# Will this change to a Trainium2 kernel pass its check?

The kernel runs 3 model parts in a row (falcon3, mt5d, qwen306) on the 8 cores of one Trainium2 chip. It is written with Tile and Bass and kept as a source tree under src/, which a build step joins into one file. The check builds it, runs it in the instruction-level simulator with the race detector on, and compares the outputs with a reference. The source before the change passes.

## The change

~~~diff
--- a/src/common/softmax.py
+++ b/src/common/softmax.py
@@ -12,6 +12,14 @@
     if other is not None:
         k.V.wait(k.V.up(k.dve.tensor_tensor(total, total, other, ALU.add)))
     return k.V.up(k.dve.reciprocal(total, total))
+def spread(k, out, sums, rows):
+    for i, r in enumerate(sums):
+        mm = k.pe.matmul(out, r.to_broadcast([128, out.shape[0]]), k.c.ident_f[:, rows], start=i == 0, stop=i == len(sums) - 1, skip_group_check=True)
+    return mm
+def over(k, out, product, sums, inverses, full, total):
+    k.V.wait(total)
+    k.V.wait(k.V.up(k.dve.reciprocal(inverses, sums)), full)
+    return k.V.up(k.dve.tensor_tensor(out, product, inverses, ALU.mult))
 def divide(k, rows, inverses, after, line=None):
     line = line or k.V
     line.wait(after)
--- a/src/mt5d/attention.py
+++ b/src/mt5d/attention.py
@@ -3,14 +3,18 @@
 from src.common.kernel import X
 from src.mt5d import qkv
 from src.mt5d.config import GROUPS, SCALE
+def masked(k):
+    p = k.m
+    for g in range(3):
+        k.pe.matmul(k.bank[3 + g][:, 0:192], k.c.ident[:], p.mask[g][:], start=True, stop=True)
 def scores(k, g):
     p = k.m
     b = k.bank[3 + g]
     k.P.wait(p.qk_in)
     for head, token, n, row in GROUPS[g]:
         half = slice(64 * head, 64 * head + 64)
-        k.pe.matmul(b[row:row + n, 0:192], p.qk[half, 0, token:token + n], p.qk[half, 1, :], start=True, stop=True)
-    return k.P.up(k.pe.matmul(b[:, 0:192], k.c.ident[:], p.mask[g][:], start=False, stop=True, skip_group_check=True))
+        mm = k.pe.matmul(b[row:row + n, 0:192], p.qk[half, 0, token:token + n], p.qk[half, 1, :], start=False, stop=True, skip_group_check=True)
+    return k.P.up(mm)
 def exps(k, g, full):
     p = k.m
     rows = k.bank[3 + g][:, 0:192]
@@ -24,26 +28,39 @@
     k.P.wait(rows)
     for u in range(2):
         full = k.pe.transpose(b[0:96, 128 * u:128 * u + 128], p.p[g][:, 96 * u:96 * u + 96], k.c.ident[:])
-    line, copy = (k.A, k.act.copy) if g == 1 else (k.V, k.dve.tensor_copy)
-    line.wait(k.P.up(full))
-    return line.up(copy(p.pT[g][:], b[0:96, 0:256].rearrange("p (u n) -> p u n", u=2)))
+    return moved(k, p.pT[g], k.P.up(full), b[0:96, 0:256].rearrange("p (u n) -> p u n", u=2), 1 if g == 2 else 2)
+def moved(k, out, full, src, split):
+    marks = []
+    for line, copy, tiles in ((k.V, k.dve.tensor_copy, slice(0, split)), (k.A, k.act.copy, slice(split, src.shape[1]))):
+        if tiles.start < tiles.stop:
+            line.wait(full)
+            marks.append(line.up(copy(out[:, tiles, :], src[:, tiles, :])))
+    return marks
+def spread(k, g, sums, bank):
+    for head, token, n, row in GROUPS[g]:
+        mm = softmax.spread(k, k.bank[bank][64 * head:64 * head + 64, token:token + n], sums, slice(row, row + n))
+    return k.P.up(mm)
+def weighed(k, g, v, pT, bank, turns):
+    k.P.wait(*turns)
+    for head, token, n, row in GROUPS[g]:
+        last = pT.shape[1] - 1
+        for t in range(last + 1):
+            mm = k.pe.matmul(k.bank[bank][64 * head:64 * head + 64, token:token + n], v[:, t, 64 * head:64 * head + 64],
+                             pT[:, t, row:row + n], start=t == 0, stop=t == last, skip_group_check=True)
+    return k.P.up(mm)
 def run(k):
     p = k.m
     qkv.run(k)
+    masked(k)
     full = [scores(k, g) for g in range(3)]
     done = [exps(k, g, full[g]) for g in range(3)]
     qkv.turn_v(k)
-    total = softmax.inverse(k, p.small[:, 3:6], done[2])
-    rows = [softmax.divide(k, p.p[g][:], p.small[:, 3 + g:4 + g], total, k.A if g == 1 else None) for g in range(3)]
-    turns = [turned(k, g, rows[g]) for g in range(3)]
-    b = k.bank[7]
+    turns = []
+    for g in range(3):
+        turns.append(turned(k, g, done[g]))
+        total = spread(k, g, [p.small[:, 3 + g:4 + g]], 3)
     k.P.wait(p.v_in)
     for g in range(3):
-        k.P.wait(turns[g])
-        for head, token, n, row in GROUPS[g]:
-            for u in range(2):
-                mm = k.pe.matmul(b[64 * head:64 * head + 64, token:token + n], p.v[:, u, 64 * head:64 * head + 64],
-                                 p.pT[g][:, u, row:row + n], start=u == 0, stop=u == 1, skip_group_check=True)
-    k.V.wait(k.P.up(mm))
-    p.mix_in = k.V.up(k.dve.tensor_copy(p.mix[:], b[:, 0:192]))
+        mm = weighed(k, g, p.v, p.pT[g], 7, turns[g])
+    p.mix_in = softmax.over(k, p.mix[:], k.bank[7][:, 0:192], k.bank[3][:, 0:192], p.inv[:], mm, total)
 
--- a/src/mt5d/cross.py
+++ b/src/mt5d/cross.py
@@ -1,7 +1,7 @@
 from src.common import softmax
 from src.common.arena import BF16
 from src.common.kernel import X
-from src.mt5d import memory, qkv
+from src.mt5d import attention, memory, qkv
 from src.mt5d.config import GROUPS, SCALE
 def scores(k, g):
     p = k.m
@@ -26,27 +26,24 @@
     k.P.wait(rows)
     for t in range(5):
         full = k.pe.transpose(b[:, 128 * t:128 * t + 128], p.cp[g][:, 128 * t:128 * t + 128], k.c.ident[:])
-    line, copy = (k.A, k.act.copy) if g == 1 else (k.V, k.dve.tensor_copy)
-    line.wait(k.P.up(full))
-    return line.up(copy(p.cpT[g][:], b[:, 0:640].rearrange("p (t n) -> p t n", t=5)))
+    return attention.moved(k, p.cpT[g], k.P.up(full), b[:, 0:640].rearrange("p (t n) -> p t n", t=5), 2 if g == 2 else 5)
 def run(k):
     p = k.m
     k.P.wait(*p.w_in["wcq"])
-    p.qk_in = qkv.factored(k, p.qk[:, 0:1, :], k.bank[6], 1, qkv.product(k, p.wcq, k.bank[6]))
+    q = qkv.product(k, p.wcq, k.bank[6])
+    memory.values(k, 7, 0, 4)
+    p.qk_in = qkv.factored(k, p.qk[:, 0:1, :], k.bank[6], 1, q)
+    memory.take_values(k, 7, 0, 4, k.V, k.dve.tensor_copy)
     full = [scores(k, g) for g in range(3)]
+    memory.values(k, 6, 4, 5)
+    memory.take_values(k, 6, 4, 5, k.A, k.act.copy)
     done = [exps(k, g, full[g]) for g in range(3)]
-    memory.values(k, (6, 7), k.V, k.dve.tensor_copy)
-    total = softmax.inverse(k, p.small[:, 6:9], done[2], p.small[:, 9:12])
-    rows = [softmax.divide(k, p.cp[g][:], p.small[:, 6 + g:7 + g], total, k.A if g == 1 else None) for g in range(3)]
-    turns = [turned(k, g, rows[g]) for g in range(3)]
-    b = k.bank[3]
-    k.P.wait(p.cv_in)
+    turns = []
     for g in range(3):
-        k.P.wait(turns[g])
-        for head, token, n, row in GROUPS[g]:
-            for t in range(5):
-                mm = k.pe.matmul(b[64 * head:64 * head + 64, token:token + n], p.cv[:, t, 64 * head:64 * head + 64],
-                                 p.cpT[g][:, t, row:row + n], start=t == 0, stop=t == 4, skip_group_check=True)
-    k.V.wait(k.P.up(mm))
-    p.mix_in = k.V.up(k.dve.tensor_copy(p.mix[:], b[:, 0:192]))
+        turns.append(turned(k, g, done[g]))
+        total = attention.spread(k, g, [p.small[:, i + g:i + g + 1] for i in (6, 9)], 3)
+    k.P.wait(*p.cv_in)
+    for g in range(3):
+        mm = attention.weighed(k, g, p.cv, p.cpT[g], 7, turns[g])
+    p.mix_in = softmax.over(k, p.mix[:], k.bank[7][:, 0:192], k.bank[3][:, 0:192], p.inv[:], mm, total)
 
--- a/src/mt5d/memory.py
+++ b/src/mt5d/memory.py
@@ -19,15 +19,16 @@
             mm = k.pe.matmul(b[:, 0:hi - lo], p.wck[:, j, :], p.memT[:, j, lo:hi], start=j == 0, stop=j == 5)
         line.wait(k.P.up(mm))
         line.up(copy(p.ck[:, lo:hi], b[:, 0:hi - lo]))
-def values(k, banks, line, copy):
+def values(k, bank, lo, hi):
+    p, b = k.m, k.bank[bank]
+    k.P.wait(*p.memT_in, *p.w_in["wcv"], *p.cv_in)
+    for t in range(lo, hi):
+        for j in range(6):
+            mm = k.pe.matmul(b[:, 128 * (t - lo):128 * (t - lo) + 128], p.memT[:, j, 128 * t:128 * t + 128], p.wcv[:, j, :],
+                             start=t == lo and j == 0, stop=j == 5, skip_group_check=True)
+    p.cv_full = k.P.up(mm)
+def take_values(k, bank, lo, hi, line, copy):
     p = k.m
-    k.P.wait(*p.memT_in, *p.w_in["wcv"])
-    for bank, lo, hi in ((banks[0], 0, 4), (banks[1], 4, 5)):
-        b = k.bank[bank]
-        for t in range(lo, hi):
-            for j in range(6):
-                mm = k.pe.matmul(b[:, 128 * (t - lo):128 * (t - lo) + 128], p.memT[:, j, 128 * t:128 * t + 128], p.wcv[:, j, :],
-                                 start=t == lo and j == 0, stop=j == 5, skip_group_check=True)
-        line.wait(k.P.up(mm))
-        p.cv_in = line.up(copy(p.cv[:, lo:hi, :], b[:, 0:128 * (hi - lo)].rearrange("p (t n) -> p t n", n=128)))
+    line.wait(p.cv_full)
+    p.cv_in.append(line.up(copy(p.cv[:, lo:hi, :], k.bank[bank][:, 0:128 * (hi - lo)].rearrange("p (t n) -> p t n", n=128))))
 
--- a/src/mt5d/plan.py
+++ b/src/mt5d/plan.py
@@ -37,6 +37,8 @@
         self.small = S.take("m_small", [128, 16], F32, live)
         self.qk = S.take("m_qk", [128, 2, 192], BF16, live)
         self.mix = S.take("m_mix", [128, 192], BF16, live)
+        self.inv = S.take("m_inv", [128, 192], F32, live)
+        self.cv_in = []
         S = a.region("S", 13, 8)
         self.vT = S.take("m_vT", [128, 192], BF16, (M_QKV, M_SELF))
         self.v = S.take("m_v", [96, 2, 128], BF16, (M_QKV, M_SELF))
~~~

## Review

Which files make up src/, and where do the mt5d and common pieces that the change touches lie?

~~~text
$ wc -l src/*
    1 src/NAME
  206 src/build.py
   42 src/common/arena.py
   95 src/common/consts.py
   38 src/common/exchange.py
   24 src/common/kernel.py
   74 src/common/lines.py
   43 src/common/norms.py
   15 src/common/products.py
   18 src/common/shards.py
   20 src/common/softmax.py
    4 src/common/stages.py
   35 src/common/stream.py
    3 src/common/tokens.py
    5 src/common/warm.py
   48 src/falcon3/attention.py
    6 src/falcon3/config.py
   43 src/falcon3/down.py
   71 src/falcon3/ffn.py
  120 src/falcon3/front.py
   49 src/falcon3/load.py
   58 src/falcon3/plan.py
   31 src/falcon3/reduce.py
   45 src/falcon3/wo.py
    6 src/main.py
   48 src/mt5d/attention.py
    7 src/mt5d/config.py
   51 src/mt5d/cross.py
   43 src/mt5d/ffn.py
   30 src/mt5d/load.py
   32 src/mt5d/memory.py
   27 src/mt5d/out.py
   48 src/mt5d/plan.py
   38 src/mt5d/qkv.py
   19 src/mt5d/reduce.py
   52 src/qwen306/attention.py
   17 src/qwen306/cache.py
    5 src/qwen306/config.py
   40 src/qwen306/ffn.py
   24 src/qwen306/load.py
   46 src/qwen306/plan.py
   62 src/qwen306/qkv.py
  201 src/schedule.py
 1890 total
~~~

The listing puts the semaphore helpers in src/common/lines.py with 74 lines. How do up and wait on a line count, and does wait accept lists and marks from several lines?

~~~text
$ cat -n src/common/lines.py | sed -n '1,74p'
1	class Counter:
2	    def __init__(self, k, name):
3	        self.k, self.sem, self.n, self.base, self.clocks = k, k.tc.alloc_semaphore(name), 0, 0, {}
4	        k.counters.append(self)
5	    def up(self, ins, by=1, line=None):
6	        ins.then_inc(self.sem, by)
7	        self.n += by
8	        self.clocks[self.n] = dict(line.seen)
9	        return self, self.n
10	def implies(mark, other):
11	    (who, n), (c, m) = mark, other
12	    return n >= m if who is c else who.clocks[n].get(c, 0) >= m
13	class Line(Counter):
14	    def __init__(self, k, eng, name):
15	        super().__init__(k, name)
16	        self.eng, self.seen, self.name, self.open = eng, {}, name, set()
17	    def up(self, ins):
18	        mark = super().up(ins, 1, self)
19	        for touched in self.open:
20	            self.k.section.touch(mark, *touched)
21	        self.open = set()
22	        return mark
23	    def wait(self, *marks):
24	        for m in marks:
25	            if m is None:
26	                continue
27	            who, n = m
28	            if n > who.base and n > self.seen.get(who, 0):
29	                self.eng.wait_ge(who.sem, n - who.base)
30	                for c, v in (*who.clocks[n].items(), (who, n)):
31	                    self.seen[c] = max(v, self.seen.get(c, 0))
32	class Engine:
33	    def __init__(self, line):
34	        self.line = line
35	    def __getattr__(self, name):
36	        method, line = getattr(self.line.eng, name), self.line
37	        def call(*args, **kw):
38	            named = (("out" if i == 0 else "", a) for i, a in enumerate(args))
39	            for key, a in (*named, *kw.items()):
40	                if hasattr(a, "tensor"):
41	                    line.open.add((a.tensor.name, key in ("out", "accum_out")))
42	            return method(*args, **kw)
43	        return call
44	class Section:
45	    def __init__(self, k):
46	        self.k, self.done, self.last = k, {}, {}
47	    def __enter__(self):
48	        for c in self.k.counters:
49	            c.base = c.n
50	        self.body = self.k.tc.tile_critical(done=self.done)
51	        self.body.__enter__()
52	        self.k.section = self
53	        return self
54	    def touch(self, mark, name, writes):
55	        who, n = mark
56	        self.last.setdefault((name, writes), {})[who] = n
57	    def marks(self, name):
58	        found = dict(self.last.get((name, True), {}))
59	        if not (found and name in self.k.arena.constants):
60	            for who, n in self.last.get((name, False), {}).items():
61	                found[who] = max(n, found.get(who, 0))
62	        found = list(found.items())
63	        return [m for m in found if not any(implies(o, m) for o in found if o is not m)]
64	    def __exit__(self, *exc):
65	        if exc[0] is None:
66	            for c in self.k.counters:
67	                if c.n > c.base:
68	                    self.done[c.sem, c.n - c.base] = []
69	                assert not getattr(c, "open", None), f"{c.name}: no mark behind the uses of {c.open}"
70	            for name in dict.fromkeys(name for name, _ in self.last):
71	                for who, n in self.marks(name):
72	                    self.done.setdefault((who.sem, n - who.base), []).append(self.k.arena.tensors[name][:])
73	        self.k.section = None
74	        return self.body.__exit__(*exc)
~~~

The listing puts src/mt5d/attention.py at 48 lines. What do exps and turned do in the old source, and on which engines and banks?

~~~text
$ cat -n src/mt5d/attention.py | sed -n '1,48p'
1	from src.common import softmax
2	from src.common.arena import BF16
3	from src.common.kernel import X
4	from src.mt5d import qkv
5	from src.mt5d.config import GROUPS, SCALE
6	def scores(k, g):
7	    p = k.m
8	    b = k.bank[3 + g]
9	    k.P.wait(p.qk_in)
10	    for head, token, n, row in GROUPS[g]:
11	        half = slice(64 * head, 64 * head + 64)
12	        k.pe.matmul(b[row:row + n, 0:192], p.qk[half, 0, token:token + n], p.qk[half, 1, :], start=True, stop=True)
13	    return k.P.up(k.pe.matmul(b[:, 0:192], k.c.ident[:], p.mask[g][:], start=False, stop=True, skip_group_check=True))
14	def exps(k, g, full):
15	    p = k.m
16	    rows = k.bank[3 + g][:, 0:192]
17	    m, r = p.small[:, g:g + 1], p.small[:, 3 + g:4 + g]
18	    k.V.wait(full)
19	    ready = softmax.shift(k, m, SCALE, k.V.up(k.dve.reduce_max(m, rows, X)))
20	    return softmax.exps(k, p.p[g][:], rows, m, SCALE, r, ready)
21	def turned(k, g, rows):
22	    p = k.m
23	    b = k.bank[g].bitcast(BF16)
24	    k.P.wait(rows)
25	    for u in range(2):
26	        full = k.pe.transpose(b[0:96, 128 * u:128 * u + 128], p.p[g][:, 96 * u:96 * u + 96], k.c.ident[:])
27	    line, copy = (k.A, k.act.copy) if g == 1 else (k.V, k.dve.tensor_copy)
28	    line.wait(k.P.up(full))
29	    return line.up(copy(p.pT[g][:], b[0:96, 0:256].rearrange("p (u n) -> p u n", u=2)))
30	def run(k):
31	    p = k.m
32	    qkv.run(k)
33	    full = [scores(k, g) for g in range(3)]
34	    done = [exps(k, g, full[g]) for g in range(3)]
35	    qkv.turn_v(k)
36	    total = softmax.inverse(k, p.small[:, 3:6], done[2])
37	    rows = [softmax.divide(k, p.p[g][:], p.small[:, 3 + g:4 + g], total, k.A if g == 1 else None) for g in range(3)]
38	    turns = [turned(k, g, rows[g]) for g in range(3)]
39	    b = k.bank[7]
40	    k.P.wait(p.v_in)
41	    for g in range(3):
42	        k.P.wait(turns[g])
43	        for head, token, n, row in GROUPS[g]:
44	            for u in range(2):
45	                mm = k.pe.matmul(b[64 * head:64 * head + 64, token:token + n], p.v[:, u, 64 * head:64 * head + 64],
46	                                 p.pT[g][:, u, row:row + n], start=u == 0, stop=u == 1, skip_group_check=True)
47	    k.V.wait(k.P.up(mm))
48	    p.mix_in = k.V.up(k.dve.tensor_copy(p.mix[:], b[:, 0:192]))
~~~

The listing puts src/mt5d/cross.py at 51 lines. What do scores and exps of the cross attention do, and which banks do they fill?

~~~text
$ cat -n src/mt5d/cross.py | sed -n '1,51p'
1	from src.common import softmax
2	from src.common.arena import BF16
3	from src.common.kernel import X
4	from src.mt5d import memory, qkv
5	from src.mt5d.config import GROUPS, SCALE
6	def scores(k, g):
7	    p = k.m
8	    k.P.wait(p.qk_in)
9	    for head, token, n, row in GROUPS[g]:
10	        half = slice(64 * head, 64 * head + 64)
11	        for bank, lo, hi in ((g, 0, 512), (3 + g, 512, 640)):
12	            mm = k.pe.matmul(k.bank[bank][row:row + n, 0:hi - lo], p.qk[half, 0, token:token + n], p.ck[half, lo:hi], start=True, stop=True)
13	    return k.P.up(mm)
14	def exps(k, g, full):
15	    p = k.m
16	    b = (k.bank[g], k.bank[3 + g][:, 0:128])
17	    m, m2, r, r2 = (p.small[:, 3 * i + g:3 * i + g + 1] for i in range(4))
18	    k.V.wait(full)
19	    k.dve.reduce_max(m, b[0][:], X)
20	    ready = softmax.shift(k, m, SCALE, k.V.up(k.dve.reduce_max(m2, b[1], X)), m2)
21	    softmax.exps(k, p.cp[g][:, 0:512], b[0][:], m, SCALE, r, ready)
22	    return softmax.exps(k, p.cp[g][:, 512:640], b[1], m, SCALE, r2, ready)
23	def turned(k, g, rows):
24	    p = k.m
25	    b = k.bank[g].bitcast(BF16)
26	    k.P.wait(rows)
27	    for t in range(5):
28	        full = k.pe.transpose(b[:, 128 * t:128 * t + 128], p.cp[g][:, 128 * t:128 * t + 128], k.c.ident[:])
29	    line, copy = (k.A, k.act.copy) if g == 1 else (k.V, k.dve.tensor_copy)
30	    line.wait(k.P.up(full))
31	    return line.up(copy(p.cpT[g][:], b[:, 0:640].rearrange("p (t n) -> p t n", t=5)))
32	def run(k):
33	    p = k.m
34	    k.P.wait(*p.w_in["wcq"])
35	    p.qk_in = qkv.factored(k, p.qk[:, 0:1, :], k.bank[6], 1, qkv.product(k, p.wcq, k.bank[6]))
36	    full = [scores(k, g) for g in range(3)]
37	    done = [exps(k, g, full[g]) for g in range(3)]
38	    memory.values(k, (6, 7), k.V, k.dve.tensor_copy)
39	    total = softmax.inverse(k, p.small[:, 6:9], done[2], p.small[:, 9:12])
40	    rows = [softmax.divide(k, p.cp[g][:], p.small[:, 6 + g:7 + g], total, k.A if g == 1 else None) for g in range(3)]
41	    turns = [turned(k, g, rows[g]) for g in range(3)]
42	    b = k.bank[3]
43	    k.P.wait(p.cv_in)
44	    for g in range(3):
45	        k.P.wait(turns[g])
46	        for head, token, n, row in GROUPS[g]:
47	            for t in range(5):
48	                mm = k.pe.matmul(b[64 * head:64 * head + 64, token:token + n], p.cv[:, t, 64 * head:64 * head + 64],
49	                                 p.cpT[g][:, t, row:row + n], start=t == 0, stop=t == 4, skip_group_check=True)
50	    k.V.wait(k.P.up(mm))
51	    p.mix_in = k.V.up(k.dve.tensor_copy(p.mix[:], b[:, 0:192]))
~~~

Lines read show hazards: bank 3 reuse by spread, bank 7 between values and weighed, cv_in as a list. Which sections in src/schedule.py hold these calls, and who else writes those banks there?

~~~text
$ cat -n src/schedule.py | sed -n '72,150p'
72	def mt5d(k):
73	    p = k.m
74	    with Section(k):
75	        qkv.masks(k)
76	        down.others(k, 6)
77	        down.product(k, (6,))
78	    with Section(k):
79	        tables(k, LN_EXP)
80	        qkv.begin(k, reduce.add_up(k, 0, 4))
81	        down.product(k, (8,), by_dve=True)
82	    qkv.send(k)
83	    with Section(k):
84	        k.w.hold(p.norm.factors(k.bank[5]))
85	        m_load.memory(k)
86	        m_load.memory_columns(k, "ck")
87	        m_load.cross_attention(k)
88	        down.product(k, (9,))
89	    qkv.send_factors(k)
90	    with Section(k):
91	        down.product(k, (7, 10))
92	    with Section(k):
93	        m_attention.run(k)
94	        k.w.hold(*out.parts(k, "wo", (0, 1, 2)))
95	        m_load.paired(k, "gate", "w_gate")
96	        m_load.paired(k, "up", "w_up")
97	    out.send(k)
98	    with Section(k):
99	        memory.turn(k, (5, 6, 7, 0, 3))
100	    with Section(k):
101	        out.take(k, 4, k.f.y0T[:, 0:6, 0:24])
102	        p.norm.begin(p.x[:], "mt5d_g_c", p.x_in, p.h)
103	        down.product(k, (12,), by_dve=True)
104	        q_attention.zeros(k)
105	    qkv.send(k)
106	    with Section(k):
107	        p.norm.factors(k.bank[5])
108	        memory.keys(k, (1, 2))
109	    qkv.send_factors(k)
110	    down.send_rest(k, 0, 160)
111	    with Section(k):
112	        k.w.hold_sent(p.h)
113	        m_load.plain(k, "down", "w_down")
114	        q_load.keys(k, 0, 8)
115	        q_load.front(k, "q")
116	        cross.run(k)
117	        k.w.hold(*out.parts(k, "wco", (4, 5, 6)))
118	        q_load.front(k, "kv")
119	    out.send(k)
120	    with Section(k):
121	        down.product(k, (11, 13))
122	        k.turner.run(k, 6, (5, 6, 7))
123	    with Section(k):
124	        out.take(k, 5, p.x[:])
125	        p.norm.begin(p.x[:], "mt5d_g_m", p.x_in, p.h)
126	        down.product(k, (14,), by_dve=True)
127	    qkv.send(k)
128	    with Section(k):
129	        p.norm.factors(k.bank[1])
130	        tables(k, GELU)
131	        down.product(k, (15,))
132	    qkv.send_factors(k)
133	    down.send_rest(k, 160, 368)
134	    with Section(k):
135	        k.w.hold_sent(p.h)
136	        q_load.values(k, 0, 6)
137	        k.turner.run(k, 6, (4, 5, 6))
138	    with Section(k):
139	        k.w.hold(m_ffn.run(k))
140	        q_load.values(k, 6, 8)
141	        q_load.rest(k)
142	    m_ffn.send_next(k)
143	    out.send(k)
144	def qwen306(k):
145	    p = k.q
146	    with Section(k):
147	        tables(k, LN_EXP)
148	        k.turner.run(k, 4, (0, 1, 2))
149	        reduce.rows(k, (5, 6), reduce.add_up(k, 1, 3))
150	    reduce.send(k)
~~~

The mt5d lines show exps delegating to src/common/softmax.py. Which engine writes the row sums there, and does the mark returned cover that write?

~~~text
$ cat -n src/common/softmax.py | sed -n '1,20p'
1	from src.common.kernel import ACT, ALU
2	def shift(k, m, scale, after, other=None):
3	    k.V.wait(after)
4	    if other is None:
5	        return k.V.up(k.dve.tensor_scalar(m, m, -scale, None, ALU.mult))
6	    return k.V.up(k.dve.tensor_scalar(m, m, other, -scale, ALU.max, ALU.mult))
7	def exps(k, out, rows, m, scale, total, after):
8	    k.A.wait(after)
9	    return k.A.up(k.act.activation(out, rows, ACT.Exp, bias=m, scale=scale, accum_out=total))
10	def inverse(k, total, after, other=None):
11	    k.V.wait(after)
12	    if other is not None:
13	        k.V.wait(k.V.up(k.dve.tensor_tensor(total, total, other, ALU.add)))
14	    return k.V.up(k.dve.reciprocal(total, total))
15	def divide(k, rows, inverses, after, line=None):
16	    line = line or k.V
17	    line.wait(after)
18	    if line is k.A:
19	        return k.A.up(k.act.activation(rows, rows, ACT.Copy, scale=inverses))
20	    return k.V.up(k.dve.tensor_scalar(rows, rows, inverses, None, ALU.mult))
~~~

Line 94 and line 117 of src/schedule.py call out.parts after the attentions, on banks 0 to 2 and 4 to 6. Which waits does src/mt5d/out.py set on mix_in and those banks?

~~~text
$ cat -n src/mt5d/out.py | sed -n '1,27p'
1	from src.common.kernel import ACT, ALU
2	from src.common.products import added
3	from src.common.tokens import pairs
4	def parts(k, name, banks):
5	    p, ready = k.m, []
6	    w, flag = getattr(p, name), k.c.core[:, 0:1]
7	    k.P.wait(p.mix_in, *p.w_in[name])
8	    for u, bank in enumerate(banks):
9	        b = k.bank[bank]
10	        for i in range(2):
11	            mm = k.pe.matmul(b[:, 192 * i:192 * i + 192], w[:, pairs(2 * u + i)], p.mix[:], start=i == 0, stop=True, skip_group_check=True)
12	        full = k.P.up(mm)
13	        for i in range(2):
14	            out, src = p.part[:, :, 2 * u + i, :], b[:, 192 * i:192 * i + 192].rearrange("p (s n) -> p s n", s=8)
15	            if u == 0 or u == 2 and i == 0:
16	                k.V.wait(full)
17	                free = k.V.up(k.dve.tensor_scalar(out, src, flag, None, ALU.mult))
18	            else:
19	                k.A.wait(full, free if u == 2 else None)
20	                ready.append(k.A.up(k.act.activation(out, src, ACT.Copy, scale=flag)))
21	    return free, ready[-1]
22	def send(k):
23	    k.x.scatter(k.m.part_in[:], k.m.part[:].rearrange("p s i n -> p s (i n)"), "R p S f -> S p R f")
24	def take(k, bank, x):
25	    p = k.m
26	    k.V.wait(added(k, k.bank[bank][:, 0:144], lambda s: p.part_in[:, s, :]))
27	    p.x_in = k.V.up(k.dve.tensor_tensor(p.x[:], k.bank[bank][:, 0:144].rearrange("p (i n) -> p i n", i=6), x, ALU.add))
~~~

mix_in guards out.parts on P, and line 19 of src/mt5d/out.py makes A wait for V on the shared bank at u == 2. moved now lets V and A read one bank unordered for g == 2. What do the docs say of two engines in one PSUM bank?

~~~text
$ grep -rnE '[Ss]ame (PSUM )?bank|same 2 ?Ki?B|one bank|bank.*(collision|conflict|concurrent|at once|two engines|race|fault|error)' docs
(library or docs, not printed)
~~~

The grep pointed to docs/trainium-docs/memories/02-psum.md, lines 183 to 206: two engines without order on one bank and quadrant are a conflict for the race detector whatever the bytes. Does that hold for two reads, as V and A make in moved for g == 2?

~~~text
$ cat -n docs/trainium-docs/memories/02-psum.md | sed -n '183,212p'
(library or docs, not printed)
~~~

The docs grep also named PsumBankConflict as the detector's error. Which files in lib/ define it, and do they treat read against read as a conflict?

~~~text
$ grep -rnE 'PsumBankConflict|psum_bank_conflict|bank conflict' lib/concourse
(library or docs, not printed)
~~~

The printed docs lines count ScalarE read against VectorE read as a collision and say the detector enforces order by bank and quadrant. The grep pointed to lib/concourse/race_detector.pyi line 44. Does that stub limit PsumBankConflict to pairs with a write, or file it as a race?

~~~text
$ cat -n lib/concourse/race_detector.pyi | sed -n '20,75p'
(library or docs, not printed)
~~~

The stub answers that PsumBankConflict is a race class that includes reads and ignores bytes, within one bank and quadrant. For g == 2 in attention.moved, V and A both read bank 2 after the same PE mark, with no mark between them. Does the changed kernel end in that race?

## Verdict

1. The change splits the copies of transposed probabilities (moved), writes masks first, spreads sums over bank 3, moves the division to the end and splits memory.values.
2. Bank 3: spread follows turned, whose P wait on done[0] covers the exps read and, through A's wait, the V maximum. Closed.
3. Bank 7 and bank 6 in cross: P waits on cv_in or qk_in before it rewrites them. cv_in is a list and is unpacked. Closed; these waits form no cycle.
4. Heaviest: old turned (attention.py lines 27-29, cross.py lines 29-31) used one engine per bank. For g == 2, moved gives V the tiles before split and A the rest, both from bank 2 and the same partitions. Each line waits for the PE mark full; neither waits for the other. out.py line 19 has A wait for V on such a shared bank.
5. The detector's stub counts reads, whatever the bytes, within one bank and quadrant. It likely fires first in self-attention at bank 2, partitions 0 to 95, as PsumBankConflict; cross repeats it.

Forecast: data race.

## The check

~~~text
tile_stack_falcon3_mt5d_qwen306.py: 41 modules, 1751 lines
E   concourse.bass_interp.WorkerRaceCondition: Worker process crashed during simulation: 1 (exit code 1), 2 (exit code 1), 3 (exit code 1), 4 (exit code 1), 6 (exit code 1), 7 (exit code 1), 8 (exit code 1)
E   Worker 1 raised bass_rust.PsumBankConflict: PSUM bank conflict (core 0): DVE READ(bank2) and the earlier Activation READ(bank2) both use PSUM bank 2, partitions 0-31, and nothing orders them: the earlier instruction is Activation instruction #74 and engine DVE is only synchronized with Activation instructions through #72. Two engines may not access one 2048-byte PSUM bank within the same 32-partition quadrant at the same time, reads included and whether or not their bytes overlap (here partitions 0-95 on Activation and 0-95 on DVE): the bank is one single-ported RAM per partition and the hardware does not arbitrate. On trn2 the NEFF runs to completion and NRT reports TRAINIUM_NC_ERROR_TYPE_PSUM_COLLISION (NRT_EXEC_COMPLETED_WITH_ERR, code 1004), a colliding read can return corrupted data and a colliding Activation or DVE write is mostly dropped; measured for every pairing of a PE write, an Activation read or write and a DVE read or write in one block, clean across quadrants and across banks. Order the two with a semaphore wait, or put them on different banks. (neuron-cc's schedul
E   Prior Instruction I-1866 : ACT TensorCopy wait:S[pe]>=71 out=[dt.bfloat16@timed_kernel/m_pT2_222_set+128:[[256, 96], [1, 128]]] in=[dt.bfloat16@bank2_set+128:[[1024, 96], [1, 128]]]  update:S[act]++1 layer=timed_kernel
E   Current Instruction I-1864 : DVE TensorCopy wait:S[pe]>=71 out=[dt.bfloat16@timed_kernel/m_pT2_222_set:[[256, 96], [1, 128]]] in=[dt.bfloat16@bank2_set:[[1024, 96], [1, 128]]]  update:S[dve]++1 layer=timed_kernel
E   Prior READ AP: PhysicalAccessPattern(ap=[[1024, 96], [1, 128]], offset=128, dtype=dt.bfloat16, dynamic_ap_info=None, memref='bank2', memsetref='bank2_set', shape_register=None, bass_ap=None)
E   Current READ AP: PhysicalAccessPattern(ap=[[1024, 96], [1, 128]], offset=0, dtype=dt.bfloat16, dynamic_ap_info=None, memref='bank2', memsetref='bank2_set', shape_register=None, bass_ap=None)
E   Prior Instruction Traceback:
E     File "test_sim_stack_falcon3_mt5d_qwen306.py", line 1161, in test_tile_stack_falcon3_mt5d_qwen306
E       _rtest()
E     File "test_sim_stack_falcon3_mt5d_qwen306.py", line 867, in test_tile_stack_falcon3_mt5d_qwen306
E       _ret = tile_stack_falcon3_mt5d_qwen306_kernel(tc, ins, outs)
E     File "src/main.py:6, in tile_stack_falcon3_mt5d_qwen306_kernel
E       schedule__run(tc, ins, outs)
E     File "src/schedule.py:199, in schedule__run
E       schedule__mt5d(k)
E     File "src/schedule.py:93, in schedule__mt5d
E       mt5d_attention__run(k)
E     File "src/mt5d/attention.py:60, in mt5d_attention__run
E       turns.append(mt5d_attention__turned(k, g, done[g]))
E     File "src/mt5d/attention.py:31, in mt5d_attention__turned
E       return mt5d_attention__moved(k, p.pT[g], k.P.up(full), b[0:96, 0:256].rearrange("p (u n) -> p u n", u=2), 1 if g == 2 else 2)
E     File "src/mt5d/attention.py:37, in mt5d_attention__moved
E       marks.append(line.up(copy(out[:, tiles, :], src[:, tiles, :])))
E     File "src/common/lines.py:42, in call
E       return method(*args, **kw)
E   Current Instruction Traceback:
E     File "test_sim_stack_falcon3_mt5d_qwen306.py", line 1161, in test_tile_stack_falcon3_mt5d_qwen306
E       _rtest()
E     File "test_sim_stack_falcon3_mt5d_qwen306.py", line 867, in test_tile_stack_falcon3_mt5d_qwen306
E       _ret = tile_stack_falcon3_mt5d_qwen306_kernel(tc, ins, outs)
E     File "src/main.py:6, in tile_stack_falcon3_mt5d_qwen306_kernel
E       schedule__run(tc, ins, outs)
E     File "src/schedule.py:199, in schedule__run
E       schedule__mt5d(k)
E     File "src/schedule.py:93, in schedule__mt5d
E       mt5d_attention__run(k)
E     File "src/mt5d/attention.py:60, in mt5d_attention__run
E       turns.append(mt5d_attention__turned(k, g, done[g]))
E     File "src/mt5d/attention.py:31, in mt5d_attention__turned
E       return mt5d_attention__moved(k, p.pT[g], k.P.up(full), b[0:96, 0:256].rearrange("p (u n) -> p u n", u=2), 1 if g == 2 else 2)
...
E       marks.append(line.up(copy(out[:, tiles, :], src[:, tiles, :])))
E     File "src/common/lines.py:42, in call
E       return method(*args, **kw)
E   (The other workers' errors are in this exception's `raised`, and on stderr.)
1 failed
~~~

## Finding the cause

The run ended in that race: DVE and Activation both read bank 2 after pe >= 71. In both attentions bank 3 + g holds scores whose readers done[g] covers, so it is free for the tiles that A copies. Does a bank of its own for them cure the conflict?

The message names PsumBankConflict on core 0: I-1864, a DVE TensorCopy, and I-1866, an Activation TensorCopy, both read bank2, partitions 0 to 95, at offsets 0 and 128. Both wait only for S[pe] >= 71; DVE is synchronized with Activation only through #72, and the copy is #74. In src/mt5d/attention.py the change made turned call moved with split 1 for g == 2, and line 37 in moved gives V the first tile and A the rest of the same bank; each line waits for full alone. The old turned gave the whole bank to one engine. turned in src/mt5d/cross.py has the same fault with split 2 of 5 tiles.

~~~diff
--- a/src/mt5d/attention.py
+++ b/src/mt5d/attention.py
@@ -24,14 +24,16 @@
     return softmax.exps(k, p.p[g][:], rows, m, SCALE, r, ready)
 def turned(k, g, rows):
     p = k.m
-    b = k.bank[g].bitcast(BF16)
+    split = 1 if g == 2 else 2
+    banks = [k.bank[i].bitcast(BF16) for i in (g, 3 + g)]
     k.P.wait(rows)
     for u in range(2):
+        b = banks[0] if u < split else banks[1]
         full = k.pe.transpose(b[0:96, 128 * u:128 * u + 128], p.p[g][:, 96 * u:96 * u + 96], k.c.ident[:])
-    return moved(k, p.pT[g], k.P.up(full), b[0:96, 0:256].rearrange("p (u n) -> p u n", u=2), 1 if g == 2 else 2)
-def moved(k, out, full, src, split):
+    return moved(k, p.pT[g], k.P.up(full), [b[0:96, 0:256].rearrange("p (u n) -> p u n", u=2) for b in banks], split)
+def moved(k, out, full, sources, split):
     marks = []
-    for line, copy, tiles in ((k.V, k.dve.tensor_copy, slice(0, split)), (k.A, k.act.copy, slice(split, src.shape[1]))):
+    for line, copy, src, tiles in ((k.V, k.dve.tensor_copy, sources[0], slice(0, split)), (k.A, k.act.copy, sources[1], slice(split, sources[1].shape[1]))):
         if tiles.start < tiles.stop:
             line.wait(full)
             marks.append(line.up(copy(out[:, tiles, :], src[:, tiles, :])))
--- a/src/mt5d/cross.py
+++ b/src/mt5d/cross.py
@@ -22,11 +22,13 @@
     return softmax.exps(k, p.cp[g][:, 512:640], b[1], m, SCALE, r2, ready)
 def turned(k, g, rows):
     p = k.m
-    b = k.bank[g].bitcast(BF16)
+    split = 2 if g == 2 else 5
+    banks = [k.bank[i].bitcast(BF16) for i in (g, 3 + g)]
     k.P.wait(rows)
     for t in range(5):
+        b = banks[0] if t < split else banks[1]
         full = k.pe.transpose(b[:, 128 * t:128 * t + 128], p.cp[g][:, 128 * t:128 * t + 128], k.c.ident[:])
-    return attention.moved(k, p.cpT[g], k.P.up(full), b[:, 0:640].rearrange("p (t n) -> p t n", t=5), 2 if g == 2 else 5)
+    return attention.moved(k, p.cpT[g], k.P.up(full), [b[:, 0:640].rearrange("p (t n) -> p t n", t=5) for b in banks], split)
 def run(k):
     p = k.m
     k.P.wait(*p.w_in["wcq"])
~~~

The check likely passes. For g == 2, V reads bank 2 and A reads bank 5, so the two copies share no bank, and the P wait on done[2] orders the new transposes behind the readers of bank 5. The remaining doubt is the F32 broadcast operand of spread.

~~~text
tile_stack_falcon3_mt5d_qwen306.py: 41 modules, 1755 lines
Relative error of output 0 in the simulator: 4.505e-03
Relative error of output 1 in the simulator: 7.334e-03
Relative error of output 2 in the simulator: 7.323e-03
1 passed
~~~

The fix was run again with one part left out at a time (lines of the changed kernel):
- src/mt5d/attention.py:27: needed; without it: E   NameError: name 'split' is not defined
- src/mt5d/attention.py:30: needed; without it: E   NameError: name 'b' is not defined
- src/mt5d/attention.py:31: needed; without it: E   NameError: name 'sources' is not defined
- src/mt5d/attention.py:34: needed; without it: E   NameError: name 'src' is not defined
- src/mt5d/cross.py:25: needed; without it: E   NameError: name 'split' is not defined
- src/mt5d/cross.py:28: needed; without it: E   NameError: name 'b' is not defined
- src/mt5d/cross.py:29: needed; without it: E   IndexError: too many indices for AP: access pattern is 2-dimensional, but 3 were indexed

## Why

In the changed src/mt5d/attention.py, turned called moved with split 1 for g == 2, so DVE copied the first tile of m_pT2 and Activation the second, both out of bank2, partitions 0 to 95. Both copies waited for pe >= 71 and neither for the other, and the first run ended in PsumBankConflict on core 0, naming these two reads. The patched version transposes the tiles that Activation copies into bank 3 + g, here bank 5, and passed. src/mt5d/cross.py had a like split and was patched in the same try, so the runs do not show whether it would have failed alone. In these runs, two engines reading disjoint columns of one bank after the same PE mark failed with nothing ordering them, while one engine per bank for these transposed copies held.

Read before the verdict: src/common/lines.py:1-74, src/mt5d/attention.py:1-48, src/mt5d/cross.py:1-51, src/schedule.py:72-150, src/common/softmax.py:1-20, src/mt5d/out.py:1-27, docs/trainium-docs/memories/02-psum.md:183-212, lib/concourse/race_detector.pyi:20-75.
